# Will this change to a Trainium2 kernel pass its check?

The kernel runs 3 model parts in a row (bertl, mixerl, mpt1b) on the 8 cores of one Trainium2 chip. It is written with Tile and Bass and kept as a source tree under src/, which a build step joins into one file. The check builds it, runs it in the instruction-level simulator with the race detector on, and compares the outputs with a reference. The source before the change passes.

## The change

~~~diff
--- a/src/bertl/oproj.py
+++ b/src/bertl/oproj.py
@@ -32,6 +32,7 @@
     for h, acc in enumerate(halves):
         norm.normalize(k, n1[:, h * 512 : (h + 1) * 512], acc, mean, rstd)
     yield Step(v=3.9)
+    yield Need("columns_b")
     yield Need("mix1_sent")
     ps, tmp = flip(k, n1, N), k.buf("x1_tmp")
     nc.vector.tensor_tensor(out=tmp, in0=ps, in1=column(k["g_a"]), op=ALU.mult)
--- a/src/bertl/plan.py
+++ b/src/bertl/plan.py
@@ -44,8 +44,8 @@
     "hid_rest": Buf((128, 4, 4, 128), "norm", "chan"),
     "part_rest": Buf((128, 4, 1024), "norm", "p.up"),
     "rcv_rest0": Buf((128, 4, 1024), "ffn5", "p.up"),
-    "n2_first": Buf((96, 1024), "norm", "norm", F32),
-    "n2_rest": Buf((64, 1024), "mffn", "p.up", F32),
+    "n2_first": Buf((96, 1024), "norm", "norm"),
+    "n2_rest": Buf((64, 1024), "mffn", "p.up"),
     "y0_first": Buf((96, 1024), "norm", "end"),
     "y0_rest": Buf((64, 1024), "mffn", "end"),
     **{f"y0_all_first{n}": Buf((128, 2, 1024), "tok", "end") for n in range(3)},
--- a/src/bertl/qkv.py
+++ b/src/bertl/qkv.py
@@ -3,17 +3,20 @@
 from src.bertl.inputs import flip_tile
 from src.common.mm import chain_steps
 from src.common.tokens import SEG_TILES
-from src.common.weave import Done, Step
+from src.common.weave import Done, Hold, Need, Step
 ALU, ACT = mybir.AluOpType, mybir.ActivationFunctionType
 def lane(k):
     for seg in range(2):
         yield from queries_and_keys(k, seg)
-    for seg in range(2):
-        k.nc.gpsimd.memset(k.keep(f"vA{seg}", k.buf("vA", seg))[:, :, :, HEAD : HEAD + 1], 1.0)
-        yield from values(k, seg, 0, 4)
-        yield from values(k, seg, 4, 1)
-        yield Done(f"v{seg}", 0.2)
-    k["columns_b"].flip()
+def values_lane(k, seg):
+    yield Need(f"qk{seg}" if seg == 0 else "max1")
+    k.nc.gpsimd.memset(k.keep(f"vA{seg}", k.buf("vA", seg))[:, :, :, HEAD : HEAD + 1], 1.0)
+    yield from values(k, seg, 0, 4)
+    yield from values(k, seg, 4, 1)
+    yield Done(f"v{seg}", 0.2)
+    if seg == 1:
+        k["columns_b"].flip()
+        yield Done("columns_b")
 def queries_and_keys(k, seg):
     tiles = SEG_TILES[seg]
     for n in ("qT", "kT", "qA", "kA"):
@@ -36,11 +39,13 @@
     yield augment(k, seg)
     yield Done(f"qk{seg}", 0.2)
 def project(k, which, seg, lo, n):
+    yield Hold(True)
     ps, at, w = k.banks.misc(), seg * SEG + lo, k[f"w_{which}"]
     yield from chain_steps(k, ps[:, :n], [(w[:, j, :], k["xT"][:, j, at : at + n]) for j in range(K_STEPS)], n, 2 if n > 256 else 8)
     bias, scale = (k["b_q8"], SCALE) if which == "q" else (k["b_k"], 1.0)
     k.nc.scalar.activation(out=k[f"{which}T{seg}"][:, lo : lo + n], in_=ps[:, :n], func=ACT.Identity, bias=bias, scale=scale)
     yield Step(s=0.3 + n / 1200, slack=2.0)
+    yield Hold(False)
 def augment(k, seg):
     for n in ("q", "k"):
         src, dst = k[f"{n}T{seg}"], k[f"{n}A{seg}"]
@@ -48,10 +53,12 @@
             k.nc.gpsimd.tensor_copy(out=dst[:HEAD, h, :], in_=src[h * HEAD : (h + 1) * HEAD, :])
     return Step()
 def values(k, seg, lo, n):
+    yield Hold(True)
     vA, ps = k[f"vA{seg}"], k.banks.misc((128, 4, 128))
     for t in range(n):
         at = seg * SEG + (lo + t) * 128
         yield from chain_steps(k, ps[:, t, :], [(k["xT"][:, j, at : at + 128], k["w_v"][:, j, :]) for j in range(K_STEPS)], 128, 8)
     k.nc.scalar.copy(out=vA[:, lo : lo + n, :, :HEAD], in_=ps[:, :n, :].rearrange("p t (h e) -> p t h e", h=HEADS))
     yield Step(s=0.3 + n * 128 / 1200, slack=2.0)
+    yield Hold(False)
 
--- a/src/bertl/scores.py
+++ b/src/bertl/scores.py
@@ -3,23 +3,22 @@
 from src.common.weave import Done, Need, Step
 ALU, AXIS = mybir.AluOpType, mybir.AxisListType
 HALF = SEG // 2
-def lane(k):
-    for seg in range(2):
-        yield Need(f"qk{seg}")
-        mx, mx1, negm = k.buf("mx", seg), k.buf("mx1", seg), k.buf("negm", seg)
+def lane(k, seg):
+    yield Need(f"qk{seg}")
+    mx, mx1, negm = k.buf("mx", seg), k.buf("mx1", seg), k.buf("negm", seg)
+    for t in range(5):
+        for r in range(2):
+            yield tile_max(k, seg, mx, t, r)
+    k.nc.vector.tensor_tensor(out=mx1, in0=mx[:, :, :, 0], in1=mx[:, :, :, 1], op=ALU.max)
+    k.nc.vector.tensor_scalar(out=negm, in0=mx1, scalar1=-1.0, scalar2=None, op0=ALU.mult)
+    yield Step(v=0.3)
+    for h in range(HEADS):
+        ps = k.banks.misc((128, SEG), mybir.dt.bfloat16)
         for t in range(5):
-            for r in range(2):
-                yield tile_max(k, seg, mx, t, r)
-        k.nc.vector.tensor_tensor(out=mx1, in0=mx[:, :, :, 0], in1=mx[:, :, :, 1], op=ALU.max)
-        k.nc.vector.tensor_scalar(out=negm, in0=mx1, scalar1=-1.0, scalar2=None, op0=ALU.mult)
-        yield Step(v=0.3)
-        for h in range(HEADS):
-            ps = k.banks.misc((128, SEG), mybir.dt.bfloat16)
-            for t in range(5):
-                k.nc.tensor.transpose(ps[HEAD : HEAD + 1, t * 128 : (t + 1) * 128], negm[:, t, h : h + 1], k.consts.eye)
-            k.nc.scalar.copy(out=k[f"qA{seg}"][HEAD : HEAD + 1, h, :], in_=ps[HEAD : HEAD + 1, :])
-            yield Step(pe=0.35, s=0.75, slack=0.7)
-        yield Done(f"max{seg}", 0.1)
+            k.nc.tensor.transpose(ps[HEAD : HEAD + 1, t * 128 : (t + 1) * 128], negm[:, t, h : h + 1], k.consts.eye)
+        k.nc.scalar.copy(out=k[f"qA{seg}"][HEAD : HEAD + 1, h, :], in_=ps[HEAD : HEAD + 1, :])
+        yield Step(pe=0.35, s=0.75, slack=0.7)
+    yield Done(f"max{seg}", 0.1)
 def tile_max(k, seg, mx, t, r):
     nc, qT, kT = k.nc, k[f"qT{seg}"], k[f"kT{seg}"]
     banks = [k.banks.single() for _ in range(HEADS)]
--- a/src/bertl/softmax.py
+++ b/src/bertl/softmax.py
@@ -1,7 +1,7 @@
 from concourse import mybir
 from src.bertl.config import HEAD, HEADS, SEG
 from src.bertl.mix import send
-from src.common.weave import Done, Need, Step
+from src.common.weave import Done, Hold, Need, Step
 ALU, ACT = mybir.AluOpType, mybir.ActivationFunctionType
 HALF = SEG // 2
 def lane(k):
@@ -25,6 +25,7 @@
     nc.scalar.activation(out=pT[:, r, :].rearrange("p (c t) -> p c t", c=2), in_=ps[:, :, :HALF], func=ACT.Exp)
     return Step(pe=0.35, s=0.7, slack=0.9)
 def weigh(k, seg, a, z, pT, mix):
+    yield Hold(True)
     nc, vA, n = k.nc, k[f"vA{seg}"], z - a
     ps, rsum = k.banks.misc((128, 3, HEADS, HEAD + 1)), k.turn("rsum")
     for t in range(a, z):
@@ -35,4 +36,5 @@
     nc.vector.reciprocal(out=rsum[:, :n, :], in_=ps[:, :n, :, HEAD])
     nc.vector.tensor_tensor(out=mix[:, a:z, :, :], in0=ps[:, :n, :, :HEAD], in1=rsum[:, :n, :].unsqueeze(3).broadcast_to([128, n, HEADS, HEAD]), op=ALU.mult)
     yield Step(v=0.2 + n * 0.15)
+    yield Hold(False)
 
--- a/src/common/warm.py
+++ b/src/common/warm.py
@@ -1,6 +1,6 @@
-EVERY = 0.5
-MOST = 20
-SCORES, UNTIL = 20.0, 85.0
+EVERY = 0.45
+MOST = 8
+SCORES = 20.0
 class Warmer:
     def __init__(self, k):
         self.k, self.z = k, k.buf("zeros")
@@ -11,6 +11,6 @@
             for _ in range(n):
                 self.k.nc.tensor.matmul(ps, lhsT=self.z[:, :128], rhs=self.z, start=True, stop=True)
     def fill(self, a, z):
-        if SCORES < a and z < UNTIL:
+        if SCORES < a:
             self.emit(min(int((z - a) / EVERY), MOST), self.k.banks.misc)
 
--- a/src/common/weave.py
+++ b/src/common/weave.py
@@ -15,6 +15,8 @@
     net: float = 0.0
 class Idle(NamedTuple):
     engine: str
+class Hold(NamedTuple):
+    on: bool
 def mm(n, columns):
     return n * max(columns / COLUMNS, TINY)
 class Lane:
@@ -23,21 +25,25 @@
 class Weaver:
     def __init__(self, idle, begin=4.5, warm=17.0, slow=1.6):
         self.now, self.clock, self.events, self.net = begin, {"v": begin, "s": begin}, {}, 0.0
-        self.warm, self.slow, self.idle = warm, slow, idle
+        self.warm, self.slow, self.idle, self.held = warm, slow, idle, False
     def start(self, lane):
         if lane.need is None:
             return lane.ready
+        if isinstance(lane.need, Hold):
+            return None if lane.need.on and self.held else lane.ready
         if isinstance(lane.need, Idle):
             return max(lane.ready, self.clock[lane.need.engine])
         at = self.events.get(lane.need.event)
         return None if at is None else max(lane.ready, at)
     def step(self, lane):
+        if isinstance(lane.need, Hold):
+            self.held = lane.need.on
         lane.need = None
         try:
             op = next(lane.work)
         except StopIteration:
             return False
-        if isinstance(op, (Need, Idle)):
+        if isinstance(op, (Need, Idle, Hold)):
             lane.need = op
         elif isinstance(op, Done):
             at = max(self.now, lane.last)
--- a/src/mixerl/plan.py
+++ b/src/mixerl/plan.py
@@ -11,7 +11,7 @@
     "row_bcd": Buf((128, 1024), "load", Y),
     "b_c16": Buf((128, 8), "load", T),
     "b_fold": Buf((128, 4), "load", Y, F32),
-    "nt": Buf((ROWS, 1024), T, T, F32),
+    "nt": Buf((ROWS, 1024), T, T),
     "h_t": Buf((ROWS, 1024), T, C),
     "hx": Buf((ROWS, 8, 128), "ffn5", T),
     "uT": Buf((128, 4, 128), T, C),
--- a/src/schedule.py
+++ b/src/schedule.py
@@ -15,7 +15,7 @@
     yield from channel_ffn.finish(k, "crit")
     yield from pnorm.lane(k)
 def side_work(k):
-    yield Need("max1")
+    yield Need("columns_b")
     yield Idle("v")
     yield mloads.prepare(k)
     yield Idle("v")
@@ -48,8 +48,8 @@
         mloads.load_rest(k)
         Weaver(k.warmer).run([
             spine(k), tail(k), norm_m.rest(k), channel_ffn.finish(k, "rest"), outputs(k), mlp.finish(k),
-            oproj.lane(k, 0), softmax.lane(k), scores.lane(k), oproj.lane(k, 1), channel_ffn.lane(k, "crit"),
-            channel_norm.residual(k), side_work(k), pfold.lane(k), bffn.lane_first(k), qkv.lane(k), bffn.lane_rest(k),
-            channel_ffn.lane(k, "rest"), mlp.lane(k),
+            oproj.lane(k, 0), softmax.lane(k), scores.lane(k, 0), scores.lane(k, 1), oproj.lane(k, 1),
+            channel_ffn.lane(k, "crit"), channel_norm.residual(k), side_work(k), pfold.lane(k), bffn.lane_first(k),
+            qkv.lane(k), qkv.values_lane(k, 0), qkv.values_lane(k, 1), bffn.lane_rest(k), channel_ffn.lane(k, "rest"), mlp.lane(k),
         ])
 
~~~

## Review

The diff moves the values chains into lanes of their own, guarded by Hold, and these chains take PSUM from k.banks.misc, as do scores, softmax and the warmer. Which lines in src define banks and which lines take a bank through misc, single or another method?

~~~text
$ grep -rnE 'banks|class Banks|def misc|def single' src
src/mpt1b/mlp.py:27:        ps, y2 = k.banks.single(), k.buf("y2", c)
src/bertl/scores.py:17:            ps = k.banks.misc((128, SEG), mybir.dt.bfloat16)
src/bertl/scores.py:25:    banks = [k.banks.single() for _ in range(HEADS)]
src/bertl/scores.py:26:    for h, ps in enumerate(banks):
src/bertl/scores.py:29:    for h, ps in enumerate(banks):
src/bertl/softmax.py:22:    nc, qA, kA, ps = k.nc, k[f"qA{seg}"], k[f"kA{seg}"], k.banks.pair()
src/bertl/softmax.py:29:    ps, rsum = k.banks.misc((128, 3, HEADS, HEAD + 1)), k.turn("rsum")
src/bertl/qkv.py:39:    ps, at, w = k.banks.misc(), seg * SEG + lo, k[f"w_{which}"]
src/bertl/qkv.py:51:    vA, ps = k[f"vA{seg}"], k.banks.misc((128, 4, 128))
src/bertl/oproj.py:15:        return [k.banks.single()[:N, :] for _ in range(2)]
src/bertl/oproj.py:16:    pair = k.banks.pair()
src/common/flip.py:4:    ps = k.banks.misc((128, blocks, rows), BF16)
src/common/warm.py:10:            ps = bank() if bank else self.k.banks.single()
src/common/warm.py:15:            self.emit(min(int((z - a) / EVERY), MOST), self.k.banks.misc)
src/common/reduce.py:4:        self.k, self.rows, self.left, self.ps = k, rows, left, k.banks.pair()
src/common/banks.py:4:class Banks:
src/common/banks.py:10:    def single(self, shape=(128, 512), dtype=F32):
src/common/banks.py:12:    def misc(self, shape=(128, 512), dtype=F32):
src/common/columns.py:15:        ps = k.banks.single((128, 1024), mybir.dt.bfloat16)
src/common/ffn.py:8:    ps = k.banks.single()
src/common/ffn.py:14:    ps = k.banks.pair()
src/common/ffn.py:23:    ps = k.banks.single()
src/common/program.py:3:from src.common.banks import Banks
src/common/program.py:14:        self.banks = Banks(self)
src/mixerl/fold.py:9:    ps, total = k.banks.misc(), k.keep("b_fold", k.buf("b_fold"))
src/mixerl/loads.py:20:    ps = k.banks.misc((128, 6), mybir.dt.bfloat16)
src/mixerl/token_mix.py:12:    ps = k.banks.misc((128, HIDDEN_TILES, 128))
src/mixerl/token_mix.py:19:    acc, delta = k.banks.pair(), k.buf("delta")
~~~

The grep showed class Banks at src/common/banks.py:4 and misc at line 12, used by values, weigh, project, flip, the warmer, fold and token_mix among others. How many buffers does each pool hold, so how many misc tiles may be live before a further one waits?

~~~text
$ cat -n src/common/banks.py | sed -n '1,30p'
1	from concourse import mybir
2	BF16, F32 = mybir.dt.bfloat16, mybir.dt.float32
3	PAIRS, SINGLES, REST = 2, 2, 2
4	class Banks:
5	    def __init__(self, k):
6	        pool = lambda name, bufs: k.stack.enter_context(k.tc.psum_pool(name=name, bufs=bufs))
7	        self.pairs, self.singles, self.rest = pool("pairs", PAIRS), pool("singles", SINGLES), pool("rest", REST)
8	    def pair(self):
9	        return self.pairs.tile([128, 2, 512], F32, tag="pair", name="pair")
10	    def single(self, shape=(128, 512), dtype=F32):
11	        return self.singles.tile(list(shape), dtype, tag="single", name="single")
12	    def misc(self, shape=(128, 512), dtype=F32):
13	        return self.rest.tile(list(shape), dtype, tag="misc", name="misc")
~~~

banks.py:3-13 shows three pools with 2 buffers each; misc tiles share 2 slots. Hazard one is a misc tile held across yields while others want the slots. How does the Weaver pick a lane, treat Hold, and call the warmer between the steps?

~~~text
$ cat -n src/common/weave.py | sed -n '1,80p'
1	from typing import NamedTuple
2	COLUMNS = 1900.0
3	TINY = 0.065
4	class Step(NamedTuple):
5	    pe: float = 0.0
6	    v: float = 0.0
7	    s: float = 0.0
8	    slack: float = 0.0
9	    lag: float = 0.0
10	class Need(NamedTuple):
11	    event: str
12	class Done(NamedTuple):
13	    event: str
14	    lag: float = 0.0
15	    net: float = 0.0
16	class Idle(NamedTuple):
17	    engine: str
18	def mm(n, columns):
19	    return n * max(columns / COLUMNS, TINY)
20	class Lane:
21	    def __init__(self, work):
22	        self.work, self.ready, self.need, self.last = work, 0.0, None, 0.0
23	class Weaver:
24	    def __init__(self, idle, begin=4.5, warm=17.0, slow=1.6):
25	        self.now, self.clock, self.events, self.net = begin, {"v": begin, "s": begin}, {}, 0.0
26	        self.warm, self.slow, self.idle = warm, slow, idle
27	    def start(self, lane):
28	        if lane.need is None:
29	            return lane.ready
30	        if isinstance(lane.need, Idle):
31	            return max(lane.ready, self.clock[lane.need.engine])
32	        at = self.events.get(lane.need.event)
33	        return None if at is None else max(lane.ready, at)
34	    def step(self, lane):
35	        lane.need = None
36	        try:
37	            op = next(lane.work)
38	        except StopIteration:
39	            return False
40	        if isinstance(op, (Need, Idle)):
41	            lane.need = op
42	        elif isinstance(op, Done):
43	            at = max(self.now, lane.last)
44	            if op.net:
45	                at = self.net = max(self.net, at) + op.net
46	            self.events[op.event] = at + op.lag
47	        else:
48	            self.now += op.pe * (self.slow if self.now < self.warm else 1.0)
49	            lane.last = self.now
50	            for e, cost in (("v", op.v), ("s", op.s)):
51	                if cost:
52	                    self.clock[e] = max(self.clock[e], self.now) + cost
53	                    lane.last = max(lane.last, self.clock[e])
54	            lane.ready = max(self.now, lane.last - op.slack) + op.lag
55	        return True
56	    def run(self, works):
57	        lanes = [Lane(w) for w in works]
58	        while lanes:
59	            starts = [(self.start(x), x) for x in lanes]
60	            lane = next((x for at, x in starts if at is not None and at <= self.now), None)
61	            if lane is None:
62	                known = [at for at, _ in starts if at is not None]
63	                assert known, f"lanes wait for {[x.need for x in lanes]}"
64	                self.idle.fill(self.now, min(known))
65	                self.now = min(known)
66	            elif not self.step(lane):
67	                lanes.remove(lane)
~~~

The Hold hunks in qkv.py wrap project and values, whose misc tiles span several yields, and the split moves the memset and the columns_b flip. What stands in the unchanged lines around them, and which tiles and weights do both lanes use?

~~~text
$ cat -n src/bertl/qkv.py | sed -n '1,57p'
1	from concourse import mybir
2	from src.bertl.config import HEAD, HEADS, K_STEPS, SCALE, SEG
3	from src.bertl.inputs import flip_tile
4	from src.common.mm import chain_steps
5	from src.common.tokens import SEG_TILES
6	from src.common.weave import Done, Step
7	ALU, ACT = mybir.AluOpType, mybir.ActivationFunctionType
8	def lane(k):
9	    for seg in range(2):
10	        yield from queries_and_keys(k, seg)
11	    for seg in range(2):
12	        k.nc.gpsimd.memset(k.keep(f"vA{seg}", k.buf("vA", seg))[:, :, :, HEAD : HEAD + 1], 1.0)
13	        yield from values(k, seg, 0, 4)
14	        yield from values(k, seg, 4, 1)
15	        yield Done(f"v{seg}", 0.2)
16	    k["columns_b"].flip()
17	def queries_and_keys(k, seg):
18	    tiles = SEG_TILES[seg]
19	    for n in ("qT", "kT", "qA", "kA"):
20	        k.keep(n + str(seg), k.buf(n, seg))
21	    for n in "qk":
22	        k.nc.gpsimd.memset(k[f"{n}A{seg}"][HEAD:, :, :], 0.0)
23	    k.nc.gpsimd.memset(k[f"kA{seg}"][HEAD : HEAD + 1, :, :], 1.0)
24	    for t in tiles[:4]:
25	        yield flip_tile(k, t)
26	        if seg == 0:
27	            k.warmer.emit(2)
28	    if seg == 0:
29	        k["columns_a"].flip()
30	        k.nc.vector.tensor_scalar(out=k.keep("b_q8", k.buf("b_q8")), in0=k["b_q"], scalar1=SCALE, scalar2=None, op0=ALU.mult)
31	    yield from project(k, "q", seg, 0, 512)
32	    yield from project(k, "k", seg, 0, 512)
33	    yield flip_tile(k, tiles[4])
34	    yield from project(k, "q", seg, 512, 128)
35	    yield from project(k, "k", seg, 512, 128)
36	    yield augment(k, seg)
37	    yield Done(f"qk{seg}", 0.2)
38	def project(k, which, seg, lo, n):
39	    ps, at, w = k.banks.misc(), seg * SEG + lo, k[f"w_{which}"]
40	    yield from chain_steps(k, ps[:, :n], [(w[:, j, :], k["xT"][:, j, at : at + n]) for j in range(K_STEPS)], n, 2 if n > 256 else 8)
41	    bias, scale = (k["b_q8"], SCALE) if which == "q" else (k["b_k"], 1.0)
42	    k.nc.scalar.activation(out=k[f"{which}T{seg}"][:, lo : lo + n], in_=ps[:, :n], func=ACT.Identity, bias=bias, scale=scale)
43	    yield Step(s=0.3 + n / 1200, slack=2.0)
44	def augment(k, seg):
45	    for n in ("q", "k"):
46	        src, dst = k[f"{n}T{seg}"], k[f"{n}A{seg}"]
47	        for h in range(HEADS):
48	            k.nc.gpsimd.tensor_copy(out=dst[:HEAD, h, :], in_=src[h * HEAD : (h + 1) * HEAD, :])
49	    return Step()
50	def values(k, seg, lo, n):
51	    vA, ps = k[f"vA{seg}"], k.banks.misc((128, 4, 128))
52	    for t in range(n):
53	        at = seg * SEG + (lo + t) * 128
54	        yield from chain_steps(k, ps[:, t, :], [(k["xT"][:, j, at : at + 128], k["w_v"][:, j, :]) for j in range(K_STEPS)], 128, 8)
55	    k.nc.scalar.copy(out=vA[:, lo : lo + n, :, :HEAD], in_=ps[:, :n, :].rearrange("p t (h e) -> p t h e", h=HEADS))
56	    yield Step(s=0.3 + n * 128 / 1200, slack=2.0)
~~~

weave.py:57-67 runs the first ready lane in list order and fills idle gaps with the warmer; qkv.py:50-56 takes its misc tile before chain_steps yields. The diff also wraps weigh. Does weigh contain a Need inside its held stretch, and what does lane do before it?

~~~text
$ cat -n src/bertl/softmax.py | sed -n '1,38p'
1	from concourse import mybir
2	from src.bertl.config import HEAD, HEADS, SEG
3	from src.bertl.mix import send
4	from src.common.weave import Done, Need, Step
5	ALU, ACT = mybir.AluOpType, mybir.ActivationFunctionType
6	HALF = SEG // 2
7	def lane(k):
8	    for seg in range(2):
9	        yield Need(f"max{seg}")
10	        pT = [k.buf("pT", h) for h in range(HEADS)]
11	        for h in range(HEADS):
12	            for r in range(5):
13	                yield exponentials(k, seg, h, r, pT[h])
14	        yield Need(f"v{seg}")
15	        mix = k.keep(f"mix{seg}", k.buf("mix", seg))
16	        for tiles in ((0, 3), (3, 5)):
17	            yield from weigh(k, seg, *tiles, pT, mix)
18	        send(k, seg)
19	        yield Done(f"mix{seg}_sent")
20	        yield Done(f"mix{seg}", 3.0, 1.7)
21	def exponentials(k, seg, h, r, pT):
22	    nc, qA, kA, ps = k.nc, k[f"qA{seg}"], k[f"kA{seg}"], k.banks.pair()
23	    for c in range(2):
24	        nc.tensor.matmul(ps[:, c, :HALF], lhsT=kA[:, h, r * 128 : (r + 1) * 128], rhs=qA[:, h, c * HALF : (c + 1) * HALF], start=True, stop=True)
25	    nc.scalar.activation(out=pT[:, r, :].rearrange("p (c t) -> p c t", c=2), in_=ps[:, :, :HALF], func=ACT.Exp)
26	    return Step(pe=0.35, s=0.7, slack=0.9)
27	def weigh(k, seg, a, z, pT, mix):
28	    nc, vA, n = k.nc, k[f"vA{seg}"], z - a
29	    ps, rsum = k.banks.misc((128, 3, HEADS, HEAD + 1)), k.turn("rsum")
30	    for t in range(a, z):
31	        for h in range(HEADS):
32	            for r in range(5):
33	                nc.tensor.matmul(ps[:, t - a, h, :], lhsT=pT[h][:, r, t * 128 : (t + 1) * 128], rhs=vA[:, r, h, :], start=r == 0, stop=r == 4)
34	        yield Step(pe=0.37)
35	    nc.vector.reciprocal(out=rsum[:, :n, :], in_=ps[:, :n, :, HEAD])
36	    nc.vector.tensor_tensor(out=mix[:, a:z, :, :], in0=ps[:, :n, :, :HEAD], in1=rsum[:, :n, :].unsqueeze(3).broadcast_to([128, n, HEADS, HEAD]), op=ALU.mult)
37	    yield Step(v=0.2 + n * 0.15)
~~~

Hold guards project, values and weigh, while the grep put misc also in fold.py:9, token_mix.py:12 and loads.py:20, without Hold. Which generator lines in src/mixerl, with yields, stand around those tiles, and do they cross a yield?

~~~text
$ grep -rnE 'yield|banks|^ *def |ps\b|Need|return' src/mixerl
src/mixerl/channel_ffn.py:5:from src.common.weave import Done, Need, Step
src/mixerl/channel_ffn.py:8:def lane(k, which):
src/mixerl/channel_ffn.py:9:    yield Need(f"h2_{which}")
src/mixerl/channel_ffn.py:17:        yield up_unit(k, k["w_cup"], h, n * 128, rhs, K_STEPS, out, "p (r i q) -> p r i q", dict(r=8, q=16), k["b_fold"])
src/mixerl/channel_ffn.py:21:        yield down_unit(k, k["w_cdown"], lambda j: hid[:, j, t, :], HIDDEN_TILES, 0, part[:, t, :], "vs" if which == "crit" else "ss")
src/mixerl/channel_ffn.py:26:            yield Done(f"m_{which}{t}", 2.3, 1.5 * (t + 1 - lo))
src/mixerl/channel_ffn.py:27:    yield Done(f"m_{which}_sent")
src/mixerl/channel_ffn.py:28:def finish(k, which):
src/mixerl/channel_ffn.py:31:    yield Need("x2")
src/mixerl/channel_ffn.py:32:    yield Need(f"m_{which}{0 if which == 'crit' else z - a - 1}")
src/mixerl/channel_ffn.py:36:            yield Need(f"m_{which}{t}")
src/mixerl/channel_ffn.py:37:        yield total.add_tile(lo // 16 + t, k[f"rcv2_crit{t}"][:, 0, :] if which == "crit" else k["rcv2_rest0"][:, t, :])
src/mixerl/channel_ffn.py:40:    yield Step(v=1.3)
src/mixerl/channel_ffn.py:41:    yield Done(f"y1_{which}")
src/mixerl/fold.py:6:def fold(k):
src/mixerl/fold.py:9:    ps, total = k.banks.misc(), k.keep("b_fold", k.buf("b_fold"))
src/mixerl/fold.py:11:        chain(k, ps[:, h : h + 1], [(w[:, j, h * 128 : (h + 1) * 128], b[:, j : j + 1]) for j in range(K_STEPS)])
src/mixerl/fold.py:12:    nc.vector.tensor_tensor(out=total, in0=ps[:, :HIDDEN_TILES], in1=k["b_cup"], op=ALU.add)
src/mixerl/fold.py:15:    return Step(pe=1.2, v=2.5)
src/mixerl/channel_norm.py:5:from src.common.weave import Done, Idle, Need, Step
src/mixerl/channel_norm.py:8:def lane(k):
src/mixerl/channel_norm.py:9:    yield Need("delta")
src/mixerl/channel_norm.py:14:    yield Step(v=4.5)
src/mixerl/channel_norm.py:15:    ps = flip(k, n, ROWS)
src/mixerl/channel_norm.py:18:        copy(out=mine, in_=ps[:, :, lo:hi])
src/mixerl/channel_norm.py:20:    yield Step(pe=0.5, v=1.1)
src/mixerl/channel_norm.py:21:    yield Done("h2_crit", 2.3, 2.6)
src/mixerl/channel_norm.py:22:    yield Done("h2_rest", 2.6, 5.7)
src/mixerl/channel_norm.py:23:def residual(k):
src/mixerl/channel_norm.py:24:    yield Need("h2_crit")
src/mixerl/channel_norm.py:25:    yield Idle("v")
src/mixerl/channel_norm.py:28:    yield Step(v=1.3)
src/mixerl/channel_norm.py:29:    yield Done("x2")
src/mixerl/loads.py:6:def load_up(k):
src/mixerl/loads.py:10:def load_rest(k):
src/mixerl/loads.py:18:def prepare(k):
src/mixerl/loads.py:20:    ps = k.banks.misc((128, 6), mybir.dt.bfloat16)
src/mixerl/loads.py:22:        nc.tensor.transpose(ps[:, at : at + 2], raw[:, cols], k.consts.eye[:2, :2])
src/mixerl/loads.py:23:    nc.vector.tensor_copy(out=k.keep("b_td", k.buf("b_td")), in_=ps)
src/mixerl/loads.py:24:    return Step(pe=0.3, v=0.2)
(55 lines in all)
~~~

softmax.py:27-37 has no Need between the tile and its last Step; fold.py:9-15 and loads.py:20-24 end their misc tile before returning one Step; token_mix.py:12 fell outside the printed lines and stays open. Hazard two is memory: the diff shrinks n2_first, n2_rest, nt. How does program.py place k.buf tiles and order their reuse?

~~~text
$ cat -n src/common/program.py | sed -n '1,75p'
1	from contextlib import ExitStack
2	from src.common.arena import Arena
3	from src.common.banks import Banks
4	from src.common.consts import Consts
5	from src.common.stream import Stream
6	from src.plan import BUFFERS, MOMENTS
7	class Program:
8	    def __init__(self, tc, ins, outs):
9	        self.tc, self.nc, self.ins, self.outs = tc, tc.nc, ins, outs
10	        self.stack = ExitStack()
11	        self.kept, self.turns, self.sends = {}, {}, []
12	    def __enter__(self):
13	        self.arena = Arena(self, BUFFERS, MOMENTS)
14	        self.banks = Banks(self)
15	        self.consts, self.stream = Consts(self), Stream(self)
16	        return self
17	    def __exit__(self, *exc):
18	        self.stack.close()
19	        return False
20	    def keep(self, name, tile):
21	        self.kept[name] = tile
22	        return tile
23	    def buf(self, name, slot=0):
24	        return self.arena.tile(name, slot)
25	    def count(self, name):
26	        n = self.turns[name] = self.turns.get(name, -1) + 1
27	        return n
28	    def turn(self, name):
29	        return self.arena.tile(name, self.count(name) % self.arena.buffers[name].slots)
30	    def __getitem__(self, name):
31	        return self.kept[name]
~~~

The diff makes n2_first, n2_rest and nt bfloat16 and moves columns_b.flip into values_lane(1), with oproj and side_work waiting for it. Which lines use these tiles, the weights and columns of columns_b, and the misc tile of token_mix.py?

~~~text
$ grep -rnE 'n2_|"nt"|columns_[ab]|column\(|"g_a"|def flip|transpose\(|xT"|"w_v"|vA|def chain_steps|HIDDEN_TILES, 128' src
src/bertl/norm_m.py:6:    n2, y0 = k.buf(f"n2_{which}"), k.keep(f"y0_{which}", k.buf(f"y0_{which}"))
src/bertl/inputs.py:6:    k.keep("xT", k.buf("xT"))
src/bertl/inputs.py:13:def flip_tile(k, t):
src/bertl/inputs.py:15:    out = k["xT"][:, :, t * 128 : (t + 1) * 128]
src/bertl/plan.py:8:    "xT": Buf((128, 8, 2 * SEG), "load", "proj"),
src/bertl/plan.py:12:    "w_v": Buf((128, 8, 128), "load", "proj"),
src/bertl/plan.py:22:    "vA": Buf((128, 5, HEADS, HEAD + 1), "proj", Z, slots=2),
src/bertl/plan.py:30:    "mixT": Buf((128, 8, SEG_OWN), A, "ffn", slots=2),
src/bertl/plan.py:47:    "n2_first": Buf((96, 1024), "norm", "norm", F32),
src/bertl/plan.py:48:    "n2_rest": Buf((64, 1024), "mffn", "p.up", F32),
src/bertl/scores.py:19:                k.nc.tensor.transpose(ps[HEAD : HEAD + 1, t * 128 : (t + 1) * 128], negm[:, t, h : h + 1], k.consts.eye)
src/bertl/loads.py:12:    k.keep("columns_a", Columns(k, "a", {n: w[f"bertl_{n}"] for n in ("b_q", "b_k", "b_v")}, nc.scalar))
src/bertl/loads.py:16:    vectors = {n: w[f"bertl_{n}"] for n in ("b_up", "g_a", "b_a")}
src/bertl/loads.py:18:    k.keep("columns_b", Columns(k, "b", vectors, nc.gpsimd))
src/bertl/softmax.py:28:    nc, vA, n = k.nc, k[f"vA{seg}"], z - a
src/bertl/softmax.py:33:                nc.tensor.matmul(ps[:, t - a, h, :], lhsT=pT[h][:, r, t * 128 : (t + 1) * 128], rhs=vA[:, r, h, :], start=r == 0, stop=r == 4)
src/bertl/qkv.py:12:        k.nc.gpsimd.memset(k.keep(f"vA{seg}", k.buf("vA", seg))[:, :, :, HEAD : HEAD + 1], 1.0)
src/bertl/qkv.py:16:    k["columns_b"].flip()
src/bertl/qkv.py:29:        k["columns_a"].flip()
src/bertl/qkv.py:40:    yield from chain_steps(k, ps[:, :n], [(w[:, j, :], k["xT"][:, j, at : at + n]) for j in range(K_STEPS)], n, 2 if n > 256 else 8)
src/bertl/qkv.py:51:    vA, ps = k[f"vA{seg}"], k.banks.misc((128, 4, 128))
src/bertl/qkv.py:54:        yield from chain_steps(k, ps[:, t, :], [(k["xT"][:, j, at : at + 128], k["w_v"][:, j, :]) for j in range(K_STEPS)], 128, 8)
src/bertl/qkv.py:55:    k.nc.scalar.copy(out=vA[:, lo : lo + n, :, :HEAD], in_=ps[:, :n, :].rearrange("p t (h e) -> p t h e", h=HEADS))
src/bertl/oproj.py:11:def column(c):
src/bertl/oproj.py:21:    mixT, w_o, own = k.buf("mixT", seg), k["w_o"], k[f"x_own{seg}"]
src/bertl/oproj.py:23:    nc.vector.tensor_tensor(out=mixT, in0=ps, in1=column(k["b_v"]), op=ALU.add)
src/bertl/oproj.py:37:    nc.vector.tensor_tensor(out=tmp, in0=ps, in1=column(k["g_a"]), op=ALU.mult)
src/common/mm.py:6:def chain_steps(k, out, pairs, columns, each=2):
src/common/flip.py:3:def flip(k, src, rows, blocks=8, strided=False):
src/common/flip.py:7:        k.nc.tensor.transpose(ps[:, j, :], src[:rows, cols], k.consts.eye[:rows, :rows])
src/common/columns.py:13:    def flip(self):
src/common/columns.py:16:        k.nc.tensor.transpose(ps[:, :n], self.raw[:n, :], k.consts.eye[:n, :n])
src/mixerl/plan.py:14:    "nt": Buf((ROWS, 1024), T, T, F32),
src/mixerl/loads.py:22:        nc.tensor.transpose(ps[:, at : at + 2], raw[:, cols], k.consts.eye[:2, :2])
src/mixerl/token_norm.py:6:    y0, tmp, h = k["y0_first"], k.buf("nt"), k.buf("h_t")
src/mixerl/token_mix.py:12:    ps = k.banks.misc((128, HIDDEN_TILES, 128))
~~~

norm_m.py:6 and token_norm.py:6 take the shrunk tiles; columns.py:13-16 flips through a single bank; the token_mix.py line does not show whether its tile crosses a yield. The xT and w_v lines give lifetimes ending at proj; vA begins there. How does the Arena named in program.py:13 order bytes used by successive tiles?

~~~text
$ cat -n src/common/arena.py | sed -n '1,70p'
1	from dataclasses import dataclass
2	from concourse import mybir
3	BF16, F32 = mybir.dt.bfloat16, mybir.dt.float32
4	ALIGN = 32
5	LIMIT = 206 * 1024
6	@dataclass(frozen=True)
7	class Buf:
8	    shape: tuple
9	    first: str
10	    last: str
11	    dtype: object = BF16
12	    slots: int = 1
13	    @property
14	    def slot_bytes(self):
15	        n = 2 if self.dtype == BF16 else 4
16	        for d in self.shape[1:]:
17	            n *= d
18	        return -(-n // ALIGN) * ALIGN
19	def place(buffers, moments, limit=LIMIT):
20	    when = {m: i for i, m in enumerate(moments)}
21	    span = {n: (when[b.first], when[b.last]) for n, b in buffers.items()}
22	    size = {n: b.slot_bytes * b.slots for n, b in buffers.items()}
23	    placed = {}
24	    for n in sorted(buffers, key=lambda n: (-(span[n][1] - span[n][0]), -size[n], n)):
25	        a, z = span[n]
26	        assert a <= z, f"{n} ends before it begins"
27	        taken = sorted((o, o + size[m]) for m, o in placed.items() if span[m][0] <= z and a <= span[m][1])
28	        at = 0
29	        for lo, hi in taken:
30	            if at + size[n] <= lo:
31	                break
32	            at = max(at, hi)
33	        assert at + size[n] <= limit, f"no room for {n}: {size[n]} bytes at {at}"
34	        placed[n] = at
35	    return placed
36	class Arena:
37	    def __init__(self, k, buffers, moments):
38	        self.buffers, self.at = buffers, place(buffers, moments)
39	        self.pool = k.stack.enter_context(k.tc.sbuf_pool(name="arena", bufs=1))
40	        self.made = 0
41	    def tile(self, name, slot=0):
42	        b = self.buffers[name]
43	        assert 0 <= slot < b.slots, (name, slot)
44	        self.made += 1
45	        return self.pool.tile(list(b.shape), b.dtype, offset=self.at[name] + slot * b.slot_bytes, name=f"{name}_{self.made}")
~~~

arena.py:19-35 shares bytes only between buffers with disjoint declared spans, and line 45 gives an explicit offset; whether the emission order honours those spans is open. Hazard three is a late values chain reading xT or w_v after proj. Which buffers in this plan.py begin after proj, and where do pT, mx, rsum and x1_tmp lie?

~~~text
$ cat -n src/bertl/plan.py | sed -n '1,62p'
1	from src.bertl.config import HEAD, HEADS, SEG, SEG_OWN, WIDTHS
2	from src.common.arena import F32, Buf
3	from src.common.tokens import OWN
4	A, Z = "att", "oproj"
5	BUFFERS = {
6	    "x0": Buf((128, 5, 1024), "load", "proj"),
7	    "x1": Buf((128, 5, 1024), "load", "proj"),
8	    "xT": Buf((128, 8, 2 * SEG), "load", "proj"),
9	    "zeros": Buf((128, 512), "load", "end"),
10	    "w_q": Buf((128, 8, 128), "load", "proj"),
11	    "w_k": Buf((128, 8, 128), "load", "proj"),
12	    "w_v": Buf((128, 8, 128), "load", "proj"),
13	    "rows_a": Buf((16, 128), "load", "proj"),
14	    "rows_b": Buf((96, 128), "load", "proj"),
15	    "cols_a": Buf((128, 16), "load", "end", F32),
16	    "cols_b": Buf((128, 96), "load", "end", F32),
17	    "b_q8": Buf((128, 1), "load", "proj", F32),
18	    "qT": Buf((128, SEG), "proj", Z, slots=2),
19	    "kT": Buf((128, SEG), "proj", Z, slots=2),
20	    "qA": Buf((128, HEADS, SEG), "proj", Z, slots=2),
21	    "kA": Buf((128, HEADS, SEG), "proj", Z, slots=2),
22	    "vA": Buf((128, 5, HEADS, HEAD + 1), "proj", Z, slots=2),
23	    "mx": Buf((128, 5, HEADS, 2), "proj", Z, F32, slots=2),
24	    "mx1": Buf((128, 5, HEADS), "proj", Z, F32, slots=2),
25	    "negm": Buf((128, 5, HEADS), "proj", Z, slots=2),
26	    "pT": Buf((128, 5, SEG), "proj", Z, slots=2),
27	    "rsum": Buf((128, 3, HEADS), "proj", Z, F32, slots=4),
28	    "mix": Buf((128, 5, HEADS, HEAD), "proj", "ffn", slots=2),
29	    "mixR": Buf((SEG_OWN, 8, 128), "load", "ffn", slots=2),
30	    "mixT": Buf((128, 8, SEG_OWN), A, "ffn", slots=2),
31	    "w_o": Buf((128, 8, 1024), "load", "ffn"),
32	    "x_own": Buf((SEG_OWN + 1, 1024), "load", "ffn", slots=2),
33	    "n1": Buf((SEG_OWN, 1024), A, "ffn", slots=2),
34	    "x1_tmp": Buf((128, 8, SEG_OWN), A, "ffn", F32),
35	    **{f"x1T{n}": Buf((128, 8, w), A, "p.up" if n == 3 else "norm") for n, w in enumerate(WIDTHS)},
36	    "x1c": Buf((128, 8, 96), A, "norm"),
37	    **{f"x1_all{n}": Buf((128, 8, 8, w), A, "chan" if n == 3 else "ffn") for n, w in enumerate(WIDTHS)},
38	    "w_up": Buf((128, 8, 512), "load", "chan"),
39	    "w_down": Buf((128, 4, 1024), "load", "chan"),
40	    "row_bd": Buf((1, 1024), "load", "p.up"),
41	    "hid_first": Buf((128, 4, 6, 128), "ffn", "ffn"),
42	    "part_first": Buf((128, 6, 1024), "ffn", "norm"),
43	    **{f"rcv_first{n}": Buf((128, w // OWN, 1024), "att", "norm") for n, w in enumerate(WIDTHS[:3])},
44	    "hid_rest": Buf((128, 4, 4, 128), "norm", "chan"),
45	    "part_rest": Buf((128, 4, 1024), "norm", "p.up"),
46	    "rcv_rest0": Buf((128, 4, 1024), "ffn5", "p.up"),
47	    "n2_first": Buf((96, 1024), "norm", "norm", F32),
48	    "n2_rest": Buf((64, 1024), "mffn", "p.up", F32),
49	    "y0_first": Buf((96, 1024), "norm", "end"),
50	    "y0_rest": Buf((64, 1024), "mffn", "end"),
51	    **{f"y0_all_first{n}": Buf((128, 2, 1024), "tok", "end") for n in range(3)},
52	    "y0_all_rest": Buf((128, 4, 1024), "mffn", "end"),
53	    "row_gm": Buf((128, 1024), "load", "p.up"),
54	    "row_bm": Buf((128, 1024), "load", "p.up"),
55	}
~~~

The plan gives vA, pT and rsum proj to oproj, xT and w_v load to proj, and mixT, n1 and x1_tmp from att, so early att tiles could lie on bytes that a late values chain still reads. How does Tile choose and release slots, and treat a tile placed over a live one?

~~~text
$ grep -rnE 'rotat|round.robin|free slot|any free|oldest|overlap|released? (when|after|once|as|at)|implicit(ly)? releas|offset=|deadlock' docs
(library or docs, not printed)
~~~

The diff adds Need columns_b before mix1_sent in oproj.py; the open point is what oproj takes before that line. Where are mixT and n1 taken, and which Need stands ahead of them?

~~~text
$ cat -n src/bertl/oproj.py | sed -n '1,50p'
1	from concourse import mybir
2	from src.bertl.config import EPS, K_STEPS, PARTS, SEG_OWN, WIDTHS
3	from src.common import norm
4	from src.common.exchange import to_all
5	from src.common.flip import flip
6	from src.common.mm import chain_steps
7	from src.common.tokens import OWN
8	from src.common.weave import Done, Need, Step
9	ALU = mybir.AluOpType
10	N = SEG_OWN
11	def column(c):
12	    return c.unsqueeze(2).broadcast_to([128, K_STEPS, N])
13	def accumulators(k, seg):
14	    if seg == 0:
15	        return [k.banks.single()[:N, :] for _ in range(2)]
16	    pair = k.banks.pair()
17	    return [pair[:N, h, :] for h in range(2)]
18	def lane(k, seg):
19	    nc = k.nc
20	    yield Need(f"mix{seg}")
21	    mixT, w_o, own = k.buf("mixT", seg), k["w_o"], k[f"x_own{seg}"]
22	    ps = flip(k, k[f"mixR{seg}"].rearrange("p r f -> p (r f)"), N)
23	    nc.vector.tensor_tensor(out=mixT, in0=ps, in1=column(k["b_v"]), op=ALU.add)
24	    yield Step(pe=0.4, v=0.85)
25	    halves = accumulators(k, seg)
26	    for h, acc in enumerate(halves):
27	        cols = slice(h * 512, (h + 1) * 512)
28	        pairs = [(k.consts.eye_ones, own[:, cols])] + [(mixT[:, j, :], w_o[:, j, cols]) for j in range(K_STEPS)]
29	        yield from chain_steps(k, acc, pairs, 512, 3)
30	    n1 = k.buf("n1", seg)
31	    mean, rstd = norm.stats(k, halves, N, EPS)
32	    for h, acc in enumerate(halves):
33	        norm.normalize(k, n1[:, h * 512 : (h + 1) * 512], acc, mean, rstd)
34	    yield Step(v=3.9)
35	    yield Need("mix1_sent")
36	    ps, tmp = flip(k, n1, N), k.buf("x1_tmp")
37	    nc.vector.tensor_tensor(out=tmp, in0=ps, in1=column(k["g_a"]), op=ALU.mult)
38	    for n, (part_seg, a, z) in enumerate(PARTS):
39	        if part_seg == seg:
40	            yield from share(k, n, tmp[:, :, a * OWN : z * OWN], WIDTHS[n])
41	def share(k, n, scaled, width):
42	    x1T, every = (k.keep(f"{b}{n}", k.buf(f"{b}{n}")) for b in ("x1T", "x1_all"))
43	    k.nc.vector.tensor_tensor(out=x1T, in0=scaled, in1=k["b_a"].unsqueeze(2).broadcast_to([128, K_STEPS, width]), op=ALU.add)
44	    yield Step(pe=0.2, v=0.9)
45	    to_all(k, every.rearrange("p r j t -> p r (j t)"), x1T.rearrange("p j t -> p (j t)"), stream=f"x1_{n % 2}")
46	    yield Done(f"x1_{n}", 2.6, 1.2 + width * 0.075)
47	    if n < 3:
48	        x1c = k.keep("x1c", k.buf("x1c")) if n == 0 else k["x1c"]
49	        at = sum(WIDTHS[:n])
50	        k.nc.gpsimd.tensor_copy(out=x1c[:, :, at : at + width], in_=x1T)
~~~

oproj.py:20-35 shows mixT and n1 taken after Need mix0 or mix1, and mix1_sent already standing before x1_tmp. token_mix.py, norm.normalize and the placed offsets were not opened. Open: misc slot order, mixT or n1 over xT or w_v, singles, bfloat16 accuracy. Does the changed kernel pass?

## Verdict

1. The change moves the values chains and columns_b.flip into later lanes, holds project, values and weigh apart, lets the warmer run past 85, and makes n2_first, n2_rest and nt bfloat16.
2. Misc banks: banks.py:3-13 gives 2. qkv.py:38-56 and softmax.py:27-37 keep a tile across yields. Before, values and project were serial in one lane, and weigh, which needs v0 first, could overlap only the values chains of segment 1. Hold now admits one such chain, and softmax.py:29-37 has no Need inside, so Weaver Hold cannot cycle there. fold.py:9-15 and loads.py:20-24 finish within one Step. Slot choice in Tile and token_mix.py:12 remain open.
3. vA: Need v0 and v1 (softmax.py:14) still precede weigh, and Done follows both values chains. Closed.
4. columns_b: the new Need precedes the g_a and b_a reads (oproj.py:37, 43). Closed for the order of emission of these two reads.
5. Singles: oproj.py:15 keeps two across yields, and columns.py:15 takes one. oproj stands ahead of values in the list (weave.py:60), so interruption is unlikely; chain_steps was not read, so open.
6. mixT and n1 start at att, xT and w_v end at proj; oproj.py:20-34 waits in segment 0 for mix0, which does not need v1; in segment 1 it waits for mix1, which follows v1 (softmax.py:8-20). Offsets were not computed: open, the heaviest risk, likely deadlock if they overlap.
7. Bfloat16 halves the bytes of these buffers; arena.py:19-35 still places by span; accuracy is open, likely within tolerance. On balance the kernel likely passes.

Forecast: passes.

## The check

~~~text
tile_stack_bertl_mixerl_mpt1b.py: 47 modules, 1222 lines
Relative error of output 0 in the simulator: 4.189e-03
Relative error of output 1 in the simulator: 5.452e-03
Relative error of output 2 in the simulator: 6.147e-03
1 passed
~~~

## What the pass rests on

The check passed with errors between 4.189e-03 and 6.147e-03, but its lines do not show which guard carries that. How does Tile choose a slot and when does it release one, which decides what removing a Hold would do?

~~~text
$ cat -n docs/trainium-docs/programming-models/02-tile.md | sed -n '18,95p'
(library or docs, not printed)
~~~

qkv.py drives its held tiles through chain_steps, whose definition the grep placed at src/common/mm.py:6. How many yields does a chain make, and can a lane higher in the list come between them?

~~~text
$ cat -n src/common/mm.py | sed -n '1,30p'
1	from src.common.weave import Step, mm
2	def chain(k, out, pairs):
3	    pairs = list(pairs)
4	    for j, (lhs, rhs) in enumerate(pairs):
5	        k.nc.tensor.matmul(out, lhsT=lhs, rhs=rhs, start=j == 0, stop=j == len(pairs) - 1)
6	def chain_steps(k, out, pairs, columns, each=2):
7	    pairs = list(pairs)
8	    for j, (lhs, rhs) in enumerate(pairs):
9	        k.nc.tensor.matmul(out, lhsT=lhs, rhs=rhs, start=j == 0, stop=j == len(pairs) - 1)
10	        if j % each == each - 1:
11	            yield Step(pe=mm(each, columns))
~~~

02-tile.md lines 18-95 say that tiles of one tag share bufs slots; they do not show slot order. mm.py:6-11 yields after each group, so another lane can come between. Does removing the exclusion of Hold in weave.py stop the kernel?

Hold in weave.py lets at most one of project, values and weigh own a misc tile across yields, so the second of the 2 misc slots in banks.py:3 stays free for tiles that finish in one step. The change puts values in lanes beside qkv and softmax. Without the exclusion two unfinished chains can own both slots, and a third misc tile, from scores, would be emitted ahead of the matmuls that finish them. The scheduler should then find TensorE waiting for a slot whose last use, on ScalarE (qkv.py:42, 55) or VectorE (softmax.py:35-36), needs matmuls that come later on TensorE.

~~~diff
--- a/src/common/weave.py
+++ b/src/common/weave.py
@@ -30,7 +30,7 @@
         if lane.need is None:
             return lane.ready
         if isinstance(lane.need, Hold):
-            return None if lane.need.on and self.held else lane.ready
+            return lane.ready
         if isinstance(lane.need, Idle):
             return max(lane.ready, self.clock[lane.need.engine])
         at = self.events.get(lane.need.event)
~~~

Deadlock at the build, likely with a message of Tile's scheduler about a misc tile waiting for a slot while values, project or weigh still has its chain unfinished.

~~~text
tile_stack_bertl_mixerl_mpt1b.py: 47 modules, 1222 lines
E   concourse.bass_interp.DeadlockException: Deadlock detected!
E   Tile misc_550 (needed by I-551, InstMatmult from src/bertl/scores.py:18) is waiting for a slot of tag 'misc' (without tag= or offset=, a tile's tag is its name) of pool 'rest' (bufs=2); all of that tag's slots are held by misc_417, misc_541.
E   If the tiles on a line above must be live at the same time, raise bufs= for their tag or give some of them another tag.
Core 0 deadlocked waiting for tile slot misc_550 (space=PSUM, bytes=262144, tag=Some("misc_rest_104")) in I-551
(cores stuck: [0]; every core's waits and its program are in check.log)
1 failed
~~~

## Why

In src/common/weave.py, Hold admits one of project, values and weigh at a time to the stretch in which it keeps a misc tile across yields; src/common/banks.py gives that tag two slots. With the exclusion removed, the build stopped: misc_550, needed by the InstMatmult from src/bertl/scores.py:18, waited while misc_417 and misc_541 held both slots. The message does not name the code behind those two tiles; that unfinished chains of project, values or weigh own them is likely, since the patch changed that exclusion alone. The runs do not isolate the columns_b Need, the bfloat16 tiles, or the order of mixT and n1 against xT and w_v. In these runs the build failed where a third misc tile was needed with both slots held, and passed where the emission order let each misc tile get a slot.

Read before the verdict: src/common/banks.py:1-30, src/common/weave.py:1-80, src/bertl/qkv.py:1-57, src/bertl/softmax.py:1-38, src/common/program.py:1-75, src/common/arena.py:1-70, src/bertl/plan.py:1-62, src/bertl/oproj.py:1-50.
